# Will this change to a Trainium2 kernel pass its check?

The kernel runs 3 model parts in a row (stable3, qwenmoe, mobilellm) on the 8 cores of one Trainium2 chip. It is written with Tile and Bass and kept as a source tree under src/, which a build step joins into one file. The check builds it, runs it in the instruction-level simulator with the race detector on, and compares the outputs with a reference. The source before the change passes.

## The change

~~~diff
--- a/src/common/stream.py
+++ b/src/common/stream.py
@@ -3,6 +3,12 @@
 from src.common.kit import BF16
 from src.common.lines import Line
 SEMS = 16
+def alternate(dst, src, run):
+    dst, src = (ap.rearrange("p (a b f) -> p b a f", b=2, f=run) for ap in (dst, src))
+    return [(dst[:, b], src[:, b]) for b in range(2)]
+def columns(dst, src, count):
+    n = dst.shape[2] // count
+    return [(dst[:, :, n * i:n * i + n], src[:, :, n * i:n * i + n]) for i in range(count)]
 @dataclass
 class Load:
     name: str
--- a/src/mobilellm/config.py
+++ b/src/mobilellm/config.py
@@ -1,4 +1,4 @@
-from src.common.stream import Load
+from src.common.stream import Load, columns
 D, MINE = 1152, 144
 SEQ, GROUPS, HEADS, E = 6, 6, 3, 64
 PAIRS = SEQ * GROUPS // 2
@@ -28,7 +28,7 @@
     def pieces(t):
         out, at = [], 0
         for name, width in (("q", D), ("k", 384), ("v", 384)):
-            out.append((t[:, :, at:at + width], ins[f"mobilellm_w_{name}"].rearrange("(i p) n -> p i n", i=2)))
+            out += columns(t[:, :, at:at + width], ins[f"mobilellm_w_{name}"].rearrange("(i p) n -> p i n", i=2), width // 384)
             at += width
         return out
     return [Load("mo_qkv", [EVEN, 2, 1920], pieces)]
@@ -45,5 +45,5 @@
         main, rest = w[:, 0:128].rearrange("r p n -> p r n"), w[:, 128:MINE]
         out.append(Load(f"mo_{name}", [128, TILES, 384], lambda t, main=main, rest=rest: [(t[:, 0:8, :], main), (t[:, 8, :], rest)]))
     wd = ins["mobilellm_w_down"].rearrange("(k p) n -> p k n", p=128)
-    return out + [Load("mo_down", [128, HID, D], lambda t: [(t[:], wd)])]
+    return out + [Load("mo_down", [128, HID, D], lambda t: columns(t[:], wd, 3))]
 
--- a/src/qwenmoe/config.py
+++ b/src/qwenmoe/config.py
@@ -1,4 +1,4 @@
-from src.common.stream import Load
+from src.common.stream import Load, columns
 D, F = 2048, 352
 EXPERTS = 4
 J = 2
@@ -22,14 +22,14 @@
             w = matrix(ins, name, e).rearrange("(c p j) n -> p c (j n)", p=128, j=J)
             for h in range(HALVES):
                 src = w[:, STEP * h:STEP * h + STEP]
-                out.append(Load(f"qw_{name}{e}{h}", [128, STEP, J * F], lambda t, src=src: [(t[:], src)]))
+                out.append(Load(f"qw_{name}{e}{h}", [128, STEP, J * F], lambda t, src=src: columns(t[:], src, 2)))
     return out
 def loads_down(ins, part):
-    first, end = {"a": (0, A), "b": (A, D)}[part]
+    first, end, count = {"a": (0, A, 3), "b": (A, D, 2)}[part]
     out = []
     for e in range(EXPERTS):
         w = matrix(ins, "down", e)[:, first:end]
         main, tail = w[0:256].rearrange("(k p) n -> p k n", p=128), w[256:352]
-        out.append(Load(f"qw_down_{part}{e}", [128, 3, end - first], lambda t, main=main, tail=tail: [(t[:, 0:2, :], main), (t[:96, 2, :], tail)]))
+        out.append(Load(f"qw_down_{part}{e}", [128, 3, end - first], lambda t, main=main, tail=tail: columns(t[:, 0:2, :], main, count) + [(t[:96, 2, :], tail)]))
     return out
 
--- a/src/stable3/config.py
+++ b/src/stable3/config.py
@@ -1,4 +1,4 @@
-from src.common.stream import Load
+from src.common.stream import Load, alternate
 D, F = 2560, 864
 CHUNKS, J = 5, 4
 TILES = CHUNKS * J
@@ -14,11 +14,12 @@
     for c in range(CHUNKS):
         for name in ("gate", "up"):
             w = ins[f"stable3_w_{name}"].rearrange("(c p j) n -> c p (j n)", p=128, j=J)[c]
-            out.append(Load(f"st_{name}{c}", [128, J * F], lambda t, w=w: [(t[:], w)]))
+            out.append(Load(f"st_{name}{c}", [128, J * F], lambda t, w=w: alternate(t[:], w, 288)))
     wd = ins["stable3_w_down"]
     for d, tiles in enumerate(DOWN_LOADS):
         rows, first = HID[tiles[0]], 128 * tiles[0]
         src = wd[first:first + rows * len(tiles), 0:MAIN].rearrange("(k p) n -> p k n", p=rows)
-        out.append(Load(f"st_down{d}", [rows, len(tiles), MAIN], lambda t, src=src: [(t[:], src)]))
+        out.append(Load(f"st_down{d}", [rows, len(tiles), MAIN],
+                        lambda t, src=src, n=len(tiles): [pair for k in range(n) for pair in alternate(t[:, k], src[:, k], 256)]))
     return out
 
--- a/src/stable3/rest.py
+++ b/src/stable3/rest.py
@@ -1,11 +1,11 @@
 from src.common.products import along
-from src.common.stream import Load
+from src.common.stream import Load, columns
 from src.stable3.config import HID, MAIN
 BANK = 3
 def loads(ins):
     wd = ins["stable3_w_down"]
     src = wd[0:768, MAIN:].rearrange("(k p) n -> p k n", p=128)
-    return [Load("st_rest", [128, 7, 512], lambda t: [(t[:, 0:6, :], src), (t[:96, 6, :], wd[768:864, MAIN:])])]
+    return [Load("st_rest", [128, 7, 512], lambda t: columns(t[:, 0:6, :], src, 2) + [(t[:96, 6, :], wd[768:864, MAIN:])])]
 def step(kit, i):
     mem, ps = kit.mem, kit.mem.bank[BANK][:96, :]
     w = kit.stream.wait(kit.nc.tensor, "st_rest")
~~~

## Review

The change splits weight loads into more pieces through new helpers named alternate and columns in src/common/stream.py. How does that file issue the pieces of a Load, which semaphores count them, and what value does a wait use?

~~~text
$ cat -n src/common/stream.py | sed -n '1,80p'
1	from dataclasses import dataclass, field
2	from src.common.arena import RING, size_of
3	from src.common.kit import BF16
4	from src.common.lines import Line
5	SEMS = 16
6	@dataclass
7	class Load:
8	    name: str
9	    shape: list
10	    pieces: object
11	    tensor: object = None
12	    ready: int = 0
13	    line: object = None
14	    after: int = 0
15	    dmas: list = field(default_factory=list)
16	class Stream:
17	    def __init__(self, kit, loads, frees):
18	        self.kit, self.loads, self.issued, self.frees, self.released = kit, loads, 0, frees, 0
19	        assert sorted(frees) == sorted(ld.name for ld in loads)
20	        self.by_name = {ld.name: ld for ld in loads}
21	        self.lines = [Line(kit.tc, f"load{i}") for i in range(SEMS)]
22	        for line in self.lines:
23	            kit.lines[line.name] = line
24	        self.freed = kit.lines["freed"] = Line(kit.tc, "freed")
25	        self.plan()
26	    def plan(self):
27	        at, spans, counts = 0, [], [0] * SEMS
28	        for i, ld in enumerate(self.loads):
29	            n = size_of(ld.shape, BF16)
30	            if at + n > RING:
31	                at = 0
32	            ld.tensor = self.kit.mem.put(f"w{i}", ld.shape, BF16, self.kit.mem.ring_at + at)
33	            ld.after = max([0] + [self.count_of(self.loads[k].name) for k, (a, b) in enumerate(spans) if a < at + n and at < b])
34	            spans.append((at, at + n))
35	            at += n
36	            ld.line, ld.dmas = self.lines[i % SEMS], ld.pieces(ld.tensor)
37	            counts[i % SEMS] += 16 * len(ld.dmas)
38	            ld.ready = counts[i % SEMS]
39	        for i in range(1, len(self.loads)):
40	            self.loads[i].after = max(self.loads[i].after, self.loads[i - 1].after)
41	    def issue(self, upto, hold=None):
42	        sync = self.kit.nc.sync
43	        for line, count in hold or ():
44	            line.wait(sync, count)
45	        last = self.loads.index(self.by_name[upto])
46	        while self.issued <= last:
47	            ld = self.loads[self.issued]
48	            if ld.after:
49	                self.freed.wait(sync, ld.after)
50	            if self.issued >= SEMS:
51	                ld.line.wait(sync, self.loads[self.issued - SEMS].ready)
52	            for dst, src in ld.dmas:
53	                count = ld.line.inc(sync.dma_start(out=dst, in_=src), 16)
54	            assert count == ld.ready
55	            self.issued += 1
56	    def wait(self, engine, name):
57	        ld = self.by_name[name]
58	        ld.line.wait(engine, ld.ready)
59	        return ld.tensor
60	    def free(self, inst, name):
61	        assert self.frees[self.released] == name, (name, self.frees[self.released])
62	        self.released += 1
63	        self.freed.inc(inst)
64	    def count_of(self, name):
65	        return self.frees.index(name) + 1
66	    def begin(self):
67	        self.first = self.released, self.issued
68	    def ends(self, sec):
69	        for i in range(self.first[0], self.released):
70	            sec.ends(self.freed, i + 1, self.by_name[self.frees[i]].tensor)
71	        for ld in self.loads[self.first[1]:self.issued]:
72	            if ld.name not in self.frees[:self.released]:
73	                sec.ends(ld.line, ld.ready, ld.tensor)
~~~

Stream.plan sets ready to the running sum of 16 per piece (lines 37-38), and issue lines 50-51 wait for the load SEMS earlier before reusing a line, so counts follow the pieces. Open hazards: columns lost by a floor division, a semaphore value limit, a queue limit, and engine order. Which widths do A, D, J and F give in qwenmoe?

~~~text
$ cat -n src/qwenmoe/config.py | sed -n '1,60p'
1	from src.common.stream import Load
2	D, F = 2048, 352
3	EXPERTS = 4
4	J = 2
5	TILES = 16
6	CHUNKS = TILES // J
7	HID = [128, 128, 96]
8	FOLD, SUM, FLIP = (0, 1), 2, (3, 4)
9	SCALE = 7
10	GATE, UP = (0, 2), (1, 3)
11	HALVES = 2
12	STEP = CHUNKS // HALVES
13	A = 1152
14	B = [(1152, 448), (1600, 448)]
15	DOWN_A, DOWN_B = ((4, 5), (6, 7)), (5, 6)
16	def matrix(ins, name, e):
17	    return ins[f"qwenmoe_w_{name}"][e] if e < 3 else ins[f"qwenmoe_w_s{name[0]}"]
18	def loads_in(ins):
19	    out = []
20	    for e in range(EXPERTS):
21	        for name in ("gate", "up"):
22	            w = matrix(ins, name, e).rearrange("(c p j) n -> p c (j n)", p=128, j=J)
23	            for h in range(HALVES):
24	                src = w[:, STEP * h:STEP * h + STEP]
25	                out.append(Load(f"qw_{name}{e}{h}", [128, STEP, J * F], lambda t, src=src: [(t[:], src)]))
26	    return out
27	def loads_down(ins, part):
28	    first, end = {"a": (0, A), "b": (A, D)}[part]
29	    out = []
30	    for e in range(EXPERTS):
31	        w = matrix(ins, "down", e)[:, first:end]
32	        main, tail = w[0:256].rearrange("(k p) n -> p k n", p=128), w[256:352]
33	        out.append(Load(f"qw_down_{part}{e}", [128, 3, end - first], lambda t, main=main, tail=tail: [(t[:, 0:2, :], main), (t[:96, 2, :], tail)]))
34	    return out
~~~

Stream.plan sums 16 per piece in lines 37-38 and hands the sum to ready, and each Line in lines 21-23 comes from src/common/lines.py. Does Line bound, clear or rebase its count, and how does its wait compare?

~~~text
$ cat -n src/common/lines.py | sed -n '1,70p'
1	from contextlib import contextmanager
2	class Line:
3	    def __init__(self, tc, name):
4	        self.sem = tc.alloc_semaphore(name)
5	        self.name = name
6	        self.total = 0
7	        self.entry = 0
8	    def inc(self, inst, n=1):
9	        inst.then_inc(self.sem, n)
10	        self.total += n
11	        return self.total
12	    def wait(self, engine, count):
13	        engine.wait_ge(self.sem, max(0, count - self.entry))
14	class Section:
15	    def __init__(self):
16	        self.done = {}
17	    def ends(self, line, count, *tensors):
18	        self.done.setdefault((line.sem, count - line.entry), []).extend(t[:] for t in tensors)
19	@contextmanager
20	def section(kit, name):
21	    for line in kit.lines.values():
22	        line.entry = line.total
23	    kit.stream.begin()
24	    sec = Section()
25	    with kit.tc.tile_critical(name=name, done=sec.done):
26	        yield sec
27	        kit.stream.ends(sec)
28	        for line in kit.lines.values():
29	            if line.total > line.entry:
30	                sec.done.setdefault((line.sem, line.total - line.entry), [])
~~~

In src/qwenmoe/config.py A is 1152, D 2048, J 2 and F 352, so the new columns split 1152 by 3, 896 by 2 and 704 by 2 without remainder. Line.wait in src/common/lines.py subtracts entry and clamps the result at 0; no upper bound stands there. Which lines of src start a DMA, touch the sync engine, or use the stream's issue and hold?

~~~text
$ grep -rnE 'dma_start|\.sync\b|\.issue\(|hold=' src
src/qwenmoe/layer.py:11:        kit.stream.issue(upto)
src/stable3/layer.py:8:        kit.x_ready = lines["xin"].inc(nc.sync.dma_start(out=mem["x_all"][:], in_=kit.ins["stable3_x"][:, :]), 16)
src/stable3/layer.py:9:        lines["tab"].inc(nc.sync.dma_start(out=mem["tab32"][:, 0:MAIN_W], in_=kit.tables[0][:, :]), 16)
src/stable3/layer.py:12:            lines["vin"].inc(nc.scalar.dma_start(out=mem["vec_in"][5 * i:5 * i + 5, :], in_=src), 16)
src/stable3/layer.py:15:        kit.stream.issue("st_down4")
src/stable3/layer.py:28:        kit.stream.issue(upto)
src/mobilellm/project.py:58:        stream.issue(upto, hold=shown)
src/mobilellm/attend.py:42:        kit.stream.issue(upto, hold=mixed)
src/mobilellm/out.py:24:        stream.issue(upto, hold=[(dve, paid)])
src/schedule.py:48:    x.at("y1 parts").halves_to_owners(mem["gotf"], mem["part_a0"], hold=True)
src/schedule.py:69:    nc.sync.dma_start(out=outs[0][:, 0:2048], in_=mem["out0"][:])
src/schedule.py:70:    nc.sync.dma_start(out=outs[1][:, 0:1152], in_=mem["out1"][:])
src/schedule.py:76:    nc.sync.dma_start(out=outs[0][:, 2048:], in_=mem["out0b"][:])
src/schedule.py:77:    nc.sync.dma_start(out=outs[1][:, 1152:], in_=mem["out1b"][:])
src/schedule.py:78:    nc.sync.dma_start(out=outs[2][:, :], in_=mem["out2"][:])
src/common/stream.py:41:    def issue(self, upto, hold=None):
src/common/stream.py:42:        sync = self.kit.nc.sync
src/common/stream.py:53:                count = ld.line.inc(sync.dma_start(out=dst, in_=src), 16)
src/common/vectors.py:18:        small.inc(nc.scalar.dma_start(out=dst, in_=src), 16)
src/common/vectors.py:27:        op = nc.gpsimd.dma_start(out=mem["place32"][32 * n:32 * n + 12, n, :], in_=kit.tables[2][:, ds(42 - core * 6, 96)])
src/common/exchange.py:28:    def expect(self, count, hold=False):
src/common/exchange.py:54:    def halves_to_owners(self, dst, src, hold=False):
~~~

Does any reader in src use ready, dmas, pieces or a load line with a fixed count?

~~~text
$ grep -rnE '\.ready\b|\.dmas|pieces|\"load|stream\.(wait|free|by_name|lines|count_of)|Load\(|loads_?[a-z]*\(' src
src/qwenmoe/down.py:4:def pieces(first, width):
src/qwenmoe/down.py:14:        for at, n, src, width in pieces(first, 288):
src/qwenmoe/down.py:21:        w = stream.wait(nc.tensor, load)
src/qwenmoe/down.py:35:                done += [(kit.lines["freed"], stream.count_of(load))] if last and b else [(pe, pe.inc(mm))]
src/qwenmoe/down.py:37:            stream.free(mm, load)
src/qwenmoe/down.py:42:        for at, n, src, wide in pieces(first, width):
src/qwenmoe/experts.py:14:            w = stream.wait(nc.tensor, load)
src/qwenmoe/experts.py:19:            stream.free(mm, load)
src/qwenmoe/experts.py:33:    scaled_g = times_rows(gs, g, 3, [(dve, scaled), (dve, tmp_read), (freed, stream.count_of(f"qw_gate{e}1"))])
src/qwenmoe/experts.py:37:    waits = [(act, silued), (freed, stream.count_of(f"qw_up{e}1"))]
src/qwenmoe/config.py:18:def loads_in(ins):
src/qwenmoe/config.py:25:                out.append(Load(f"qw_{name}{e}{h}", [128, STEP, J * F], lambda t, src=src: [(t[:], src)]))
src/qwenmoe/config.py:27:def loads_down(ins, part):
src/qwenmoe/config.py:33:        out.append(Load(f"qw_down_{part}{e}", [128, 3, end - first], lambda t, main=main, tail=tail: [(t[:, 0:2, :], main), (t[:96, 2, :], tail)]))
src/qwenmoe/fill.py:21:        w = kit.stream.wait(kit.nc.tensor, f"qw_down_b{e}")
src/qwenmoe/fill.py:33:                kit.stream.free(mm, freed)
src/qwenmoe/fill.py:35:                self.done[done] = (kit.lines["freed"], kit.stream.count_of(freed))
src/qwenmoe/fill.py:38:            self.shown = (kit.lines["freed"], kit.stream.count_of(freed)) if freed else (kit.lines["pe"], kit.lines["pe"].inc(mm))
src/qwenmoe/fill.py:51:            if name in self.kit.stream.by_name:
src/qwenmoe/fill.py:52:                tensor = self.kit.stream.by_name[name].tensor
src/stable3/down.py:11:        w = stream.wait(nc.tensor, f"st_down{d}")
src/stable3/down.py:16:        stream.free(mms[-1], f"st_down{d}")
src/stable3/down.py:17:    return [(pe, pe.inc(mm)) for mm in mms[:3]] + [(kit.lines["freed"], stream.count_of("st_down4"))]
src/stable3/config.py:12:def loads(ins):
src/stable3/config.py:17:            out.append(Load(f"st_{name}{c}", [128, J * F], lambda t, w=w: [(t[:], w)]))
src/stable3/config.py:22:        out.append(Load(f"st_down{d}", [rows, len(tiles), MAIN], lambda t, src=src: [(t[:], src)]))
src/stable3/rest.py:5:def loads(ins):
src/stable3/rest.py:8:    return [Load("st_rest", [128, 7, 512], lambda t: [(t[:, 0:6, :], src), (t[:96, 6, :], wd[768:864, MAIN:])])]
src/stable3/rest.py:11:    w = kit.stream.wait(kit.nc.tensor, "st_rest")
src/stable3/gate_up.py:12:            w = stream.wait(nc.tensor, load)
src/stable3/gate_up.py:29:            stream.free(mm, load)
src/stable3/gate_up.py:37:        ready = silu(kit, part, mem.bank[GATE[bank]][:rows, cols], freed, stream.count_of("st_gate4"))
src/stable3/gate_up.py:38:        up = (kit.lines["pe"], up_done) if bank == 0 else (freed, stream.count_of("st_up4"))
src/mobilellm/config.py:27:def loads_project(ins):
src/mobilellm/config.py:28:    def pieces(t):
src/mobilellm/config.py:34:    return [Load("mo_qkv", [EVEN, 2, 1920], pieces)]
src/mobilellm/config.py:35:def loads_past(ins, name):
src/mobilellm/config.py:37:    return [Load(f"mo_{name}", [96, 36, 128], lambda t: [(t[:], src)])]
src/mobilellm/config.py:38:def loads_out(ins):
src/mobilellm/config.py:40:    return [Load("mo_o", [128, TILES, MINE], lambda t: [(t[:], src)])]
(88 lines in all)
~~~

The list cut off at 40 of 88 lines; in those lines every reader waits through stream.wait or count_of, and fill.py line 52 takes a tensor directly. Which sections and order does src/schedule.py give, and what shares the sync engine with the loads?

~~~text
$ cat -n src/schedule.py | sed -n '1,80p'
1	from concourse.engine_type import EngineType
2	from src.common import consts, outputs, vectors
3	from src.common.arena import Arena
4	from src.common.exchange import Exchange, mine_pieces, row_pieces
5	from src.common.kit import Kit
6	from src.common.lines import Line, section
7	from src.common.stream import Stream
8	from src.mobilellm import attend, finish, keys, mlp, out, project
9	from src.mobilellm import config as mobilellm_config
10	from src.mobilellm.config import MINE
11	from src.qwenmoe import config as qwenmoe_config
12	from src.qwenmoe import head
13	from src.qwenmoe import layer as qwenmoe
14	from src.qwenmoe.fill import Fill
15	from src.stable3 import config as stable3_config
16	from src.stable3 import layer as stable3
17	from src.stable3 import rest as stable3_rest
18	def loads(ins):
19	    b = qwenmoe_config.loads_down(ins, "b")
20	    return (stable3_config.loads(ins) + qwenmoe_config.loads_in(ins) + qwenmoe_config.loads_down(ins, "a")
21	            + mobilellm_config.loads_past(ins, "k") + mobilellm_config.loads_project(ins) + b[:1] + mobilellm_config.loads_past(ins, "v")
22	            + b[1:3] + mobilellm_config.loads_out(ins) + b[3:] + stable3_rest.loads(ins) + mobilellm_config.loads_mlp(ins))
23	def frees(names):
24	    a = [name for name in names if name.startswith("qw_down_a")]
25	    rest = [name for name in names if name not in a]
26	    at = rest.index("mo_qkv") + 1
27	    return rest[:at] + a + rest[at:]
28	def run(tc, ins, outs):
29	    kit = Kit(tc, ins, outs)
30	    mem = kit.mem = Arena(kit.nc)
31	    kit.lines = {name: Line(tc, name) for name in ("xin", "tab", "vin", "small", "place", "pe", "act", "dve", "pool")}
32	    with mem.stack, tc.manual_schedule(engines={EngineType.Pool, EngineType.SP}), Exchange(kit) as x:
33	        stream = loads(ins)
34	        kit.stream = Stream(kit, stream, frees([ld.name for ld in stream]))
35	        consts.embed(kit)
36	        first_layer(kit, mem, x)
37	        second_layer(kit, mem, x)
38	        third_layer(kit, mem, x)
39	def first_layer(kit, mem, x):
40	    stable3.run(kit, "qw_up31")
41	    x.at("y0 parts").rows_to_owners((mem["got1"][:], mem["part1"][:]))
42	def second_layer(kit, mem, x):
43	    vectors.spread(kit)
44	    head.run(kit)
45	    x.at("h2").slots_to_all(mem["ht2"], mem["h2t"], mem["ss2_all"], mem["ss2_row"])
46	    x.at("y0 rows").to_rank0(row_pieces(mem["out0"], mem["y0"], 4, 512))
47	    qwenmoe.run(kit, "mo_v")
48	    x.at("y1 parts").halves_to_owners(mem["gotf"], mem["part_a0"], hold=True)
49	def third_layer(kit, mem, x):
50	    nc, outs = kit.nc, kit.outs
51	    kit.fill = Fill(kit)
52	    keys.run(kit)
53	    project.run(kit, "st_rest")
54	    x.at("qkv parts").sequences_to_owners(mem["gq"], mem["pq"])
55	    qwenmoe.second_half(kit)
56	    x.at("second parts").halves_to_owners(mem["gots"], mem["part_a1"])
57	    attend.run(kit, "mo_up")
58	    x.at("mix").slots_to_all(mem["mt_all"], mem["mt"])
59	    filled(kit, "mix", 10)
60	    outputs.mine(kit, "y1r", ("gotf", "gots"), 1)
61	    out.run(kit, "mo_down")
62	    x.at("h4").mine_to_all(mem["h4a"], mem["h4b"], mem["pay"])
63	    x.at("h4 sums").row_to_all(mem["ss_all"], mem["ss_row"])
64	    x.at("y1 rows").to_rank0([p for h in range(2) for p in mine_pieces(mem["out1"][48 * h:48 * h + 48], mem["y1r"][:, h, :], MINE)])
65	    filled(kit, "h4", 12, last=True)
66	    mlp.run(kit)
67	    x.at("rest parts").rows_to_owners((mem["got2"][:], mem["part_b"][:]), (mem["got_o"][:], mem["part_o"][:]))
68	    x.at("mlp parts").halves_to_owners(mem["got4"], mem["part4"])
69	    nc.sync.dma_start(out=outs[0][:, 0:2048], in_=mem["out0"][:])
70	    nc.sync.dma_start(out=outs[1][:, 0:1152], in_=mem["out1"][:])
71	    outputs.rows(kit, "y1b", "got2", 0, 2, 448, 6)
72	    outputs.rows(kit, "y0r", "got_o", 0, 1, 512, 7)
73	    x.at("rest rows").to_rank0(row_pieces(mem["out1b"], mem["y1b"], 2, 448) + row_pieces(mem["out0b"], mem["y0r"], 1, 512))
74	    finish.run(kit)
75	    x.at("y2 rows").to_rank0(mine_pieces(mem["out2"], mem["y2"], MINE))
76	    nc.sync.dma_start(out=outs[0][:, 2048:], in_=mem["out0b"][:])
77	    nc.sync.dma_start(out=outs[1][:, 1152:], in_=mem["out1b"][:])
78	    nc.sync.dma_start(out=outs[2][:, :], in_=mem["out2"][:])
79	def filled(kit, name, steps, last=False):
80	    with section(kit, f"fill_{name}") as sec:
~~~

In src/schedule.py, lines 69 to 78 put the output DMAs on nc.sync after the mlp, and SP is scheduled by hand at line 32. The stable3 changes also use alternate with runs 288 and 256. The splits of the stable3 down loads depend on MAIN, DOWN_LOADS and the rows per tile. Does src/stable3/config.py make 3456 and MAIN divisible by twice the run?

~~~text
$ cat -n src/stable3/config.py | sed -n '1,26p'
1	from src.common.stream import Load
2	D, F = 2560, 864
3	CHUNKS, J = 5, 4
4	TILES = CHUNKS * J
5	HID = [128] * 6 + [96]
6	GATE, UP = (0, 1), (2, 3)
7	FLIP = (4, 5, 6, 7)
8	VEC = 0
9	DOWN = (4, 5, 6, 7)
10	MAIN = 2048
11	DOWN_LOADS = [(0, 1), (2, 3), (4,), (5,), (6,)]
12	def loads(ins):
13	    out = []
14	    for c in range(CHUNKS):
15	        for name in ("gate", "up"):
16	            w = ins[f"stable3_w_{name}"].rearrange("(c p j) n -> c p (j n)", p=128, j=J)[c]
17	            out.append(Load(f"st_{name}{c}", [128, J * F], lambda t, w=w: [(t[:], w)]))
18	    wd = ins["stable3_w_down"]
19	    for d, tiles in enumerate(DOWN_LOADS):
20	        rows, first = HID[tiles[0]], 128 * tiles[0]
21	        src = wd[first:first + rows * len(tiles), 0:MAIN].rearrange("(k p) n -> p k n", p=rows)
22	        out.append(Load(f"st_down{d}", [rows, len(tiles), MAIN], lambda t, src=src: [(t[:], src)]))
23	    return out
~~~

In src/stable3/config.py 3456 and MAIN 2048 divide by 576 and 512. The change also splits q and the mo_down load. Which widths and row counts does src/mobilellm/config.py give to those pieces?

~~~text
$ cat -n src/mobilellm/config.py | sed -n '1,50p'
1	from src.common.stream import Load
2	D, MINE = 1152, 144
3	SEQ, GROUPS, HEADS, E = 6, 6, 3, 64
4	PAIRS = SEQ * GROUPS // 2
5	BAND = 5
6	PITCH = 38
7	KEYS = 193
8	NEW = 96
9	TILES = 9
10	def row_of(i):
11	    return 32 * (i // BAND) + 6 * (i % BAND)
12	HID = 3
13	ROWS_MINE = [(0, 128), (128, 16)]
14	EVEN = 72
15	PROJECT = (0, 1, 2)
16	UPPER = 64
17	SUMS = 960
18	LOWER = 962
19	PQ_AT = (0, LOWER, 384, LOWER + 384, 768, LOWER + 768)
20	XT, SQ = 4, 4
21	X_LATE = 7
22	SPARE = 2
23	KEY_FLIP = (0, 1)
24	QK, V, SS, FLIP, ROT, SCORES, MIX, PN = (0, 3), 1, 2, 4, 7, 0, 2, 1
25	def both(ap, rows=128):
26	    return ap[:rows, 0:128].rearrange("p (i t) -> p i t", i=2)[:, :, 0:48]
27	def loads_project(ins):
28	    def pieces(t):
29	        out, at = [], 0
30	        for name, width in (("q", D), ("k", 384), ("v", 384)):
31	            out.append((t[:, :, at:at + width], ins[f"mobilellm_w_{name}"].rearrange("(i p) n -> p i n", i=2)))
32	            at += width
33	        return out
34	    return [Load("mo_qkv", [EVEN, 2, 1920], pieces)]
35	def loads_past(ins, name):
36	    src = ins[f"mobilellm_{name}_past"].rearrange("b g (p h) e -> p (b g) (h e)", h=2)
37	    return [Load(f"mo_{name}", [96, 36, 128], lambda t: [(t[:], src)])]
38	def loads_out(ins):
39	    src = ins["mobilellm_w_o"].rearrange("(k p) n -> p k n", p=128)
40	    return [Load("mo_o", [128, TILES, MINE], lambda t: [(t[:], src)])]
41	def loads_mlp(ins):
42	    out = []
43	    for name in ("gate", "up"):
44	        w = ins[f"mobilellm_w_{name}"].rearrange("(r f) n -> r f n", f=MINE)
45	        main, rest = w[:, 0:128].rearrange("r p n -> p r n"), w[:, 128:MINE]
46	        out.append(Load(f"mo_{name}", [128, TILES, 384], lambda t, main=main, rest=rest: [(t[:, 0:8, :], main), (t[:, 8, :], rest)]))
47	    wd = ins["mobilellm_w_down"].rearrange("(k p) n -> p k n", p=128)
48	    return out + [Load("mo_down", [128, HID, D], lambda t: [(t[:], wd)])]
~~~

The earlier reader list was cut off at 40 lines. How do the mobilellm readers wait for their loads?

~~~text
$ grep -rnE 'stream\.(wait|free|by_name|lines|count_of)|\.ready\b|\.dmas|by_name\[|lines\[.load' src/mobilellm
src/mobilellm/mlp.py:22:        w = stream.wait(nc.tensor, f"mo_{name}")
src/mobilellm/mlp.py:27:        stream.free(mm, f"mo_{name}")
src/mobilellm/mlp.py:38:                    (dve, at), (freed, stream.count_of(f"mo_{name}"))) for name, b in (("gate", GATE), ("up", UP))]
src/mobilellm/mlp.py:43:    w = stream.wait(nc.tensor, "mo_down")
src/mobilellm/mlp.py:50:        done.append((kit.lines["freed"], stream.count_of("mo_down")) if b else (pe, pe.inc(mm)))
src/mobilellm/mlp.py:51:    stream.free(mm, "mo_down")
src/mobilellm/project.py:25:    w = stream.wait(nc.tensor, "mo_qkv")
src/mobilellm/project.py:43:        done.append((pe, pe.inc(mm)) if c < 2 else (kit.lines["freed"], stream.count_of("mo_qkv")))
src/mobilellm/project.py:44:    stream.free(mm, "mo_qkv")
src/mobilellm/attend.py:7:    v = stream.wait(nc.tensor, "mo_v")
src/mobilellm/attend.py:23:    stream.free(mm, "mo_v")
src/mobilellm/attend.py:26:    done, out = (kit.lines["freed"], stream.count_of("mo_v")), []
src/mobilellm/out.py:11:        w = stream.wait(nc.tensor, "mo_o")
src/mobilellm/out.py:16:        stream.free(mm, "mo_o")
src/mobilellm/out.py:17:        freed.wait(nc.vector, stream.count_of("mo_o"))
src/mobilellm/keys.py:8:        raw = stream.wait(nc.tensor, "mo_k")
src/mobilellm/keys.py:22:                stream.free(op, "mo_k")
src/mobilellm/keys.py:23:                done = (kit.lines["freed"], stream.count_of("mo_k"))
~~~

In src/mobilellm the loads are awaited through stream.wait and released through free, with no fixed count. The hold in src/mobilellm/project.py line 58 stands ahead of later loads on sync. Which lines raise the counts it waits for, and do any of them need those later loads?

~~~text
$ cat -n src/mobilellm/project.py | sed -n '22,75p'
22	    return scaled, dve.inc(nc.vector.tensor_tensor(out=sq[:], in0=x32[:], in1=x32[:], op=ALU.mult))
23	def products(kit, scaled, squared):
24	    nc, mem, pe, dve, stream = kit.nc, kit.mem, kit.lines["pe"], kit.lines["dve"], kit.stream
25	    w = stream.wait(nc.tensor, "mo_qkv")
26	    dve.wait(nc.tensor, scaled)
27	    done = []
28	    for c, b in enumerate(PROJECT):
29	        if c == 2:
30	            dve.wait(nc.tensor, squared)
31	            for i in range(2):
32	                mms = along(kit, [mem.bank[SQ][:48, 0:1]], mem["sq3"][:, i, :], [kit.c32["ones"][:EVEN, 0:1]], i == 0, i == 1)
33	            summed = pe.inc(mms[-1])
34	        for i in range(2):
35	            width = 384 if c < 2 else 192
36	            for g in range(2):
37	                at = 768 * c + width * g
38	                rhs = w[:, i, at:at + width]
39	                if at < D:
40	                    rhs = rhs.rearrange("p (g h e) -> p h g e", g=2, h=3)
41	                mm = nc.tensor.matmul(mem.bank[b][UPPER * g:UPPER * g + 48, 0:width], lhsT=mem["xg"][:, i, :], rhs=rhs, start=i == 0, stop=i == 1,
42	                                      skip_group_check=True, tile_position=(0, UPPER * g))
43	        done.append((pe, pe.inc(mm)) if c < 2 else (kit.lines["freed"], stream.count_of("mo_qkv")))
44	    stream.free(mm, "mo_qkv")
45	    return done, (pe, summed)
46	def run(kit, upto):
47	    mem, stream, pe = kit.mem, kit.stream, kit.lines["pe"]
48	    pq = mem["pq"]
49	    with section(kit, "mo_project") as sec:
50	        scaled, squared = features(kit)
51	        warm(kit, SPARE, 2)
52	        done, sums = products(kit, scaled, squared)
53	        x_added = pe.inc(added(kit, X_LATE, ROWS_MINE))
54	        jobs = [(*at, pq[:, 384 * c:384 * c + width], mem.bank[b][:112, 0:width]) for c, (at, b, width) in enumerate(zip(done, PROJECT, (384, 384, 192)))]
55	        shown = deal(kit, jobs[:2])
56	        shown += deal(kit, [(*sums, pq[:48, SUMS:SUMS + 2].bitcast(F32), mem.bank[SQ][:48, 0:1])], "act")
57	        shown += deal(kit, jobs[2:])
58	        stream.issue(upto, hold=shown)
59	        shown += deal(kit, [(pe, x_added, mem["xt"][:], both(mem.bank[X_LATE]))])
60	        ends(sec, shown, *(mem[t] for t in ("gotf", "xt", "xg", "x32", "sq3", "pq", "ga", "gain2", "tab16", "tab32")),
61	             *(mem.bank[b] for b in (*PROJECT, XT, X_LATE)))
~~~

In src/mobilellm/project.py the hold waits for deal results of products, which need mo_qkv; src/schedule.py lines 20 to 22 list mo_qkv before st_rest, so those results likely need no later load. Device queue capacity stays without a read line. Does the check confirm that the changed kernel passes?

## Verdict

1. The change cuts weight loads into more DMAs; tiles, ring offsets and load order stay.
2. Counts: stream.py lines 36-38 take ready from len(dmas), and line 54 asserts it. Readers call stream.wait, which uses the new ready. Lines 50-51 keep load i+16 behind the full count of load i when both are issued in one section, so later increments cannot meet an earlier wait there.
3. Sections: lines.py lines 28-30 list, for each line that rose in the section, its total less entry, so the largest done value follows the added pieces.
4. Overwrite: for a load whose after is not 0, stream.py lines 48-49 wait for freed once, ahead of its pieces on sync.
5. Coverage: 1152 = 3 x 384, 896 = 2 x 448, 704 = 2 x 352, 512 = 2 x 256, 3456 = 6 x 2 x 288 and 2048 = 4 x 2 x 256, so no column is dropped. Source and destination are permuted alike, so values stay.
6. Race between pieces: they write disjoint columns; mo_qkv already interleaves three pieces.
7. Queue capacity: it stays without a read line, so this stays open. The hold in project.py line 58 waits for results of mo_qkv, listed before st_rest, so a cycle there is unlikely.
8. The heaviest risk is the piece count, and it follows the change.

Forecast: passes.

## The check

~~~text
tile_stack_stable3_qwenmoe_mobilellm.py: 40 modules, 1484 lines
Relative error of output 0 in the simulator: 3.066e-03
Relative error of output 1 in the simulator: 4.716e-03
Relative error of output 2 in the simulator: 6.200e-03
1 passed
~~~

## What the pass rests on

The changed kernel passes, with output errors of 3.066e-03, 4.716e-03 and 6.200e-03. Safety rests on ready covering all pieces in Stream.wait (line 58 before the change) where a load is read in the section that issues it. How do the libraries describe a SemaphoreRace when a wait can be met by part of several DMAs?

~~~text
$ grep -rnE '(SemaphoreRace|semaphore race|[Ss]emaphore.*different (increments|updates)|ambiguous.*semaphore)' lib/concourse
(library or docs, not printed)
~~~

The pass leaves open how a partial count would be reported, and the wait line moved with the added helpers. Where do ready and the wait stand in the changed file?

~~~text
$ grep -rnE ready src/common/stream.py
18:    ready: int = 0
44:            ld.ready = counts[i % SEMS]
57:                ld.line.wait(sync, self.loads[self.issued - SEMS].ready)
60:            assert count == ld.ready
64:        ld.line.wait(engine, ld.ready)
79:                sec.ends(ld.line, ld.ready, ld.tensor)
~~~

The library search printed no lines, so it shows no rule for SemaphoreRace; src/common/stream.py line 64 is the engine wait on ready, once in the file. The edit leaves sync's wait in line 57 and the section ends whole. Does a wait for one piece fewer per extra piece fail as a race?

The engine wait in Stream.wait, src/common/stream.py line 64, asks for ready, the running sum of 16 for each piece on the load's line up to and including that load. It guards the matmuls' reads of every piece where a load is read in the section that issues it. The kernel should fail with a semaphore race on a load semaphore, likely that of st_gate0 in the first section.

~~~diff
--- a/src/common/stream.py
+++ b/src/common/stream.py
@@ -61,7 +61,7 @@
             self.issued += 1
     def wait(self, engine, name):
         ld = self.by_name[name]
-        ld.line.wait(engine, ld.ready)
+        ld.line.wait(engine, ld.ready - 16 * (len(ld.dmas) - 1))
         return ld.tensor
     def free(self, inst, name):
         assert self.frees[self.released] == name, (name, self.frees[self.released])
~~~

Semaphore race: the build likely succeeds, and the race detector likely reports SemaphoreRace in the first section, on a load semaphore whose wait for 16 either of two DMAs in flight can meet.

~~~text
tile_stack_stable3_qwenmoe_mobilellm.py: 40 modules, 1484 lines
E   concourse.bass_interp.WorkerRaceCondition: Worker process crashed during simulation: 1 (exit code 1), 2 (exit code 1), 3 (exit code 1), 4 (exit code 1), 5 (exit code 1), 6 (exit code 1), 7 (exit code 1), 8 (exit code 1)
E   Worker 1 raised bass_rust.SemaphoreRace: PE (I-385) waits for semaphore $124 load0 >= 16, which can be met by SP (I-241) (incremented it to 16) and also by SP (I-242) (incremented it to 32): on hardware the wait may pass after either.
E   (The other workers' errors are in this exception's `raised`, and on stderr.)
1 failed
~~~

## Why

In src/common/stream.py, Stream.plan adds 16 to the count of a load's line for every piece, and Stream.wait asks for that count, so the wait follows a split. The helper alternate gives st_gate0, the first load, two pieces on semaphore load0, hence 32. The changed kernel passed with this wait. With the wait in Stream.wait lowered by 16 for each piece beyond the first, worker 1 raised SemaphoreRace: PE's wait for load0 >= 16 could be met by SP's increment to 16 and also by its increment to 32. The runs do not isolate the waits before a load line is reused, the waits for freed, the section ends or the coverage of the columns.

In these runs, engine waits for the full running count of a load's pieces held, and the check failed once several-piece loads were waited for with less.

Read before the verdict: src/common/stream.py:1-80, src/qwenmoe/config.py:1-60, src/common/lines.py:1-70, src/schedule.py:1-80, src/stable3/config.py:1-26, src/mobilellm/config.py:1-50, src/mobilellm/project.py:22-75.
